# Will this change to a Trainium2 kernel pass its check?

The kernel runs 3 model parts in a row (whispe, codegen350, persimmon) on the 8 cores of one Trainium2 chip. It is written with Tile and Bass and kept as a source tree under src/, which a build step joins into one file. The check builds it, runs it in the instruction-level simulator with the race detector on, and compares the outputs with a reference. The source before the change passes.

## The change

~~~diff
--- a/src/codegen350/loads.py
+++ b/src/codegen350/loads.py
@@ -1,5 +1,5 @@
 from src.common.stream import by_chunk, chunked, gated
-BEHIND = {8: "r_mix0"}
+BEHIND = {8: "r_h1"}
 def loads(K):
     m, w = K.mem, lambda n: K.ins["codegen350_" + n]
     wu, wd = by_chunk(w("w_up")), w("w_down").rearrange("(k p) n -> p k n", p=128)
--- a/src/codegen350/order.py
+++ b/src/codegen350/order.py
@@ -15,14 +15,17 @@
     heads(K, 0)
     K.pool.wait_ge(*quadnorm.arrived(K, 4))
     before.deal(K, 2)
+    for k in (2, 3):
+        fuse.chunk(K, k)
     heads(K, 1)
     before_out.send(K, 0)
     before_out.send(K, 1)
-    for k in (2, 3):
+    for k in (4, 5):
         fuse.upper(K, k)
     ffn.up(K, 1, 0)
     ffn.gelu(K, 1, 0)
-    fuse.upper(K, 4)
+    for k in (6, 7):
+        fuse.upper(K, k)
     K.pe.wait_ge(S.rr, 4)
     K.pe.wait_ge(S.ev, 6)
     K.pe.wait_ge(S.hs, 5)
@@ -33,7 +36,7 @@
     K.act.preload_act_table_set("exp_and_others")
     K.pe.wait_ge(S.ve, 2)
     scores.maxima_row(K, HEADS, 3, 1, on_dve=True)
-    for k in (2, 3, 4):
+    for k in (4, 5, 6, 7):
         fuse.lower(K, k)
     ffn.hidden(K, 1, 0, 0)
     qkv.wait_heads(K)
@@ -56,8 +59,6 @@
             ffn.down(K, 1, n, T)
         ffn.deal(K, 1, n)
     scores.score_half(K, HEADS, 4, 0, 1, banks=(5, 6))
-    for k in (5, 6):
-        fuse.chunk(K, k)
     scores.maxima_row(K, HEADS, 4, 0, on_dve=True)
     softmax.piece(K, HEADS, 4, 0, 0)
     softmax.piece(K, HEADS, 4, 0, 1)
@@ -68,7 +69,6 @@
     softmax.values(K, HEADS, 4, 0, 0)
     softmax.values(K, HEADS, 4, 0, 1)
     ffn.mixed(K, 0)
-    fuse.chunk(K, 7)
     ffn.hidden(K, 0, 0, 0)
     ffn.hidden(K, 0, 0, 1)
     out.add(K, 1)
--- a/src/common/kit.py
+++ b/src/common/kit.py
@@ -8,6 +8,11 @@
         self.tc, self.nc, self.ins, self.outs, self.mem, self.sem = tc, tc.nc, ins, outs, mem, sem
         nc = tc.nc
         self.pe, self.act, self.dve, self.pool, self.sp = nc.tensor, nc.scalar, nc.vector, nc.gpsimd, nc.sync
+        self.dv = 0
+    def settle(self, ins):
+        ins.then_inc(self.sem.dv, 1)
+        self.dv += 1
+        self.dve.wait_ge(self.sem.dv, self.dv)
 def row(vec, first=0, count=None):
     v = vec[first : first + count] if count else vec[:]
     return v.rearrange("(o c) -> o c", o=1)
--- a/src/common/quadnorm.py
+++ b/src/common/quadnorm.py
@@ -1,14 +1,11 @@
 from src.common.exchange import HERE, gather
 from src.common.kit import ALU, BF, EPS
-DV0 = 12
 def chain_bank(K, q):
     return K.mem.bank(7 if q in (0, 2) else 6)
 def read(K, q, src):
     S, st, mv = K.sem, K.mem.stat[:, q, :], K.mem.mv[:, q, :]
-    K.dve.bn_stats(out=st, in_=src).then_inc(S.dv, 1)
-    K.dve.wait_ge(S.dv, DV0 + 4 * q + 1)
-    K.dve.bn_aggr(out=mv, in_=st).then_inc(S.dv, 1)
-    K.dve.wait_ge(S.dv, DV0 + 4 * q + 2)
+    K.settle(K.dve.bn_stats(out=st, in_=src))
+    K.settle(K.dve.bn_aggr(out=mv, in_=st))
     K.dve.scalar_tensor_tensor(out=mv[:, 1:2], in0=mv[:, 0:1], scalar=mv[:, 0:1], in1=mv[:, 1:2], op0=ALU.mult, op1=ALU.add).then_inc(S.cmb, 1)
 def combine(K, q):
     S, m = K.sem, K.mem
@@ -19,16 +16,14 @@
     mom = chain_bank(K, q)[:, 256:258]
     cent, out, var, rstd = m.cent[:, q % 2, :], m.hq[:, q % 2, :], m.var[:, q : q + 1], m.rstd[:, q : q + 1]
     K.dve.wait_ge(S.cmo, q + 1)
-    K.dve.tensor_scalar(out=var, in0=mom[:, 0:1], scalar1=mom[:, 0:1], scalar2=mom[:, 1:2], op0=ALU.mult, op1=ALU.subtract).then_inc(S.dv, 1)
-    K.dve.wait_ge(S.dv, DV0 + 4 * q + 3)
+    K.settle(K.dve.tensor_scalar(out=var, in0=mom[:, 0:1], scalar1=mom[:, 0:1], scalar2=mom[:, 1:2], op0=ALU.mult, op1=ALU.subtract))
     K.dve.tensor_scalar(out=var, in0=var, scalar1=-1.0, scalar2=EPS, op0=ALU.mult, op1=ALU.add).then_inc(S.vr, 1)
     K.pool.wait_ge(S.vr, q + 1)
     K.pool.tensor_tensor(out=rstd, in0=var, in1=m.half[:], op=ALU.pow).then_inc(S.pw, 1)
     if gain is not None:
         if tables:
             K.dve.wait_ge(*tables)
-        K.dve.scalar_tensor_tensor(out=cent, in0=src, scalar=mom[:, 0:1], in1=gain, op0=ALU.subtract, op1=ALU.mult).then_inc(S.dv, 1)
-        K.dve.wait_ge(S.dv, DV0 + 4 * q + 4)
+        K.settle(K.dve.scalar_tensor_tensor(out=cent, in0=src, scalar=mom[:, 0:1], in1=gain, op0=ALU.subtract, op1=ALU.mult))
     K.dve.wait_ge(S.pw, q + 1)
     if q >= 2:
         K.dve.wait_ge(S.tq, q - 1)
--- a/src/persimmon/config.py
+++ b/src/persimmon/config.py
@@ -3,9 +3,10 @@
 NAME = "persimmon_"
 CHUNKS, TILES, PIECES = 8, 8, 4
 DOWN = (2, 3, 4, 5, 6, 7, 0, 1)
+WD = [(k, n) for n in range(2) for k in (2, 4, 6)] + [(2, 2), (4, 2), (0, 0), (0, 1), (6, 2), (0, 2), (2, 3), (4, 3), (6, 3), (0, 3)]
 BLOCK = 5
 TILE0 = 20
-LOADS = [*(f"wu{c + 8 * f}" for c in range(8) for f in range(2)), *(f"wd{k}{n}" for n in range(4) for k in DOWN[::2]), "bd"]
+LOADS = [*(f"wu{c + 8 * f}" for c in range(8) for f in range(2)), *(f"wd{k}{n}" for k, n in WD), "bd"]
 def load(name):
     return len(FIRST) + len(SECOND) + LOADS.index(name)
 
--- a/src/persimmon/loads.py
+++ b/src/persimmon/loads.py
@@ -1,7 +1,7 @@
 from src.common.kit import quarter, row
 from src.common.stream import gated
-from src.persimmon.config import DOWN
-BEHIND = {0: "r_h0", 5: "r_h4", 17: "r_h5"}
+from src.persimmon.config import WD
+BEHIND = {8: "r_h3", 12: "r_h4", 24: "r_h5"}
 def loads(K):
     S, m, w = K.sem, K.mem, lambda n: K.ins["persimmon_" + n]
     wu = w("w_up").rearrange("(f j p u) n -> p (f j) u n", f=2, j=4, u=2)
@@ -9,10 +9,7 @@
     gates = {0: [(S.fu, 8)], 2: [(S.q, 9), (S.tab, 1)], 4: [(S.q, 9)], 6: [(S.zp, 3)]}
     out = [
         *[(m.wu3[:, c], wu[:, c // 2, c % 2]) for low in range(8) for c in (low, low + 8)],
-        *[
-            (m.wd3[:, k : k + 2, quarter(n, 512)], wd[:, k : k + 2, quarter(n, 512)], *gates[k])
-            for n in range(4) for k in DOWN[::2]
-        ],
+        *[(m.wd3[:, k : k + 2, quarter(n, 512)], wd[:, k : k + 2, quarter(n, 512)], *gates[k]) for k, n in WD],
         (m.bd3[:], row(w("b_down")), (S.dn, 12)),
     ]
     return gated(K, out, BEHIND)
--- a/src/whispe/norm_in.py
+++ b/src/whispe/norm_in.py
@@ -7,10 +7,8 @@
     K.dve.wait_ge(*landed(K, load(f"x{i}")))
     for g in range(2):
         ins = K.dve.bn_stats(out=st[:, g, :], in_=m.x[:, i, 512 * g : 512 * g + 512])
-    ins.then_inc(S.dv, 1)
-    K.dve.wait_ge(S.dv, 2 * i + 1)
-    K.dve.bn_aggr(out=mv, in_=st.rearrange("p g s -> p (g s)")).then_inc(S.dv, 1)
-    K.dve.wait_ge(S.dv, 2 * i + 2)
+    K.settle(ins)
+    K.settle(K.dve.bn_aggr(out=mv, in_=st.rearrange("p g s -> p (g s)")))
     K.dve.tensor_scalar(out=rstd, in0=mv[:, 1:2], scalar1=EPS, scalar2=None, op0=ALU.add).then_inc(S.st, 1)
     K.pool.wait_ge(S.st, i + 1)
     K.pool.tensor_tensor(out=rstd, in0=rstd, in1=m.half[:], op=ALU.pow).then_inc(S.pw1, 1)
--- a/src/whispe/order.py
+++ b/src/whispe/order.py
@@ -91,33 +91,28 @@
     for step, *what in steps:
         step(*what)
 def blocks(K):
+    oproj.turn(K, 1)
     K.pe.wait_ge(K.sem.tq4, 2)
-    consts.warm(K, 10, 0)
-    oproj.turn(K, 1)
     consts.warm(K, 5, 0)
     oproj.project(K, 1)
-    consts.warm(K, 14, 0)
+    oproj.turn(K, 2)
+    consts.warm(K, 5, 0)
+    oproj.project(K, 2)
+    quadnorm.combine(K, 1)
+    oproj.finish(K, 1)
     for m in range(4):
         ffn.up(K, 0, m)
         if m == 0:
-            quadnorm.combine(K, 1)
-            oproj.finish(K, 1)
+            quadnorm.combine(K, 2)
+            oproj.finish(K, 2)
+            quadnorm.turn(K, 1, 1)
         if m == 2:
-            quadnorm.turn(K, 1, 1)
-            oproj.turn(K, 2)
-        if m == 3:
-            oproj.project(K, 2)
+            quadnorm.turn(K, 2, 2)
     ffn.down_first(K, 0)
-    quadnorm.combine(K, 2)
-    oproj.finish(K, 2)
     pieces(K, 0)
     deal(K, 0)
     for m in range(4):
         ffn.up(K, 1, m)
-        if m == 0:
-            quadnorm.turn(K, 2, 2)
-        if m % 2:
-            fuse.chunk(K, m // 2)
     tables.widen(K)
     ffn.down_first(K, 1)
     pieces(K, 1)
@@ -134,6 +129,8 @@
             tables.turn(K)
         if m == 2:
             quadnorm.turn(K, 3, 0)
+        if m % 2:
+            fuse.chunk(K, m // 2)
     ffn.down_first(K, 2)
     out.add(K, 1)
     next_norm.read(K, 1)
~~~

## Review

The diff replaces the fixed dv counts in quadnorm.py by K.settle and moves quadnorm.combine, quadnorm.turn and oproj.turn in whispe/order.py, so the same quarter functions now run in a new sequence. Which banks, semaphores and tile halves do read, combine, finish and turn use for each q, and which waits name a fixed count?

~~~text
$ cat -n src/common/quadnorm.py | sed -n '1,70p'
1	from src.common.exchange import HERE, gather
2	from src.common.kit import ALU, BF, EPS
3	DV0 = 12
4	def chain_bank(K, q):
5	    return K.mem.bank(7 if q in (0, 2) else 6)
6	def read(K, q, src):
7	    S, st, mv = K.sem, K.mem.stat[:, q, :], K.mem.mv[:, q, :]
8	    K.dve.bn_stats(out=st, in_=src).then_inc(S.dv, 1)
9	    K.dve.wait_ge(S.dv, DV0 + 4 * q + 1)
10	    K.dve.bn_aggr(out=mv, in_=st).then_inc(S.dv, 1)
11	    K.dve.wait_ge(S.dv, DV0 + 4 * q + 2)
12	    K.dve.scalar_tensor_tensor(out=mv[:, 1:2], in0=mv[:, 0:1], scalar=mv[:, 0:1], in1=mv[:, 1:2], op0=ALU.mult, op1=ALU.add).then_inc(S.cmb, 1)
13	def combine(K, q):
14	    S, m = K.sem, K.mem
15	    K.pe.wait_ge(S.cmb, q + 1)
16	    K.pe.matmul(chain_bank(K, q)[:, 256:258], lhsT=m.quad[:].rearrange("k j t -> k (j t)"), rhs=m.mv[:, q, :], start=True, stop=True).then_inc(S.cmo, 1)
17	def finish(K, q, src, gain=None, bias=None, tables=None):
18	    S, m = K.sem, K.mem
19	    mom = chain_bank(K, q)[:, 256:258]
20	    cent, out, var, rstd = m.cent[:, q % 2, :], m.hq[:, q % 2, :], m.var[:, q : q + 1], m.rstd[:, q : q + 1]
21	    K.dve.wait_ge(S.cmo, q + 1)
22	    K.dve.tensor_scalar(out=var, in0=mom[:, 0:1], scalar1=mom[:, 0:1], scalar2=mom[:, 1:2], op0=ALU.mult, op1=ALU.subtract).then_inc(S.dv, 1)
23	    K.dve.wait_ge(S.dv, DV0 + 4 * q + 3)
24	    K.dve.tensor_scalar(out=var, in0=var, scalar1=-1.0, scalar2=EPS, op0=ALU.mult, op1=ALU.add).then_inc(S.vr, 1)
25	    K.pool.wait_ge(S.vr, q + 1)
26	    K.pool.tensor_tensor(out=rstd, in0=var, in1=m.half[:], op=ALU.pow).then_inc(S.pw, 1)
27	    if gain is not None:
28	        if tables:
29	            K.dve.wait_ge(*tables)
30	        K.dve.scalar_tensor_tensor(out=cent, in0=src, scalar=mom[:, 0:1], in1=gain, op0=ALU.subtract, op1=ALU.mult).then_inc(S.dv, 1)
31	        K.dve.wait_ge(S.dv, DV0 + 4 * q + 4)
32	    K.dve.wait_ge(S.pw, q + 1)
33	    if q >= 2:
34	        K.dve.wait_ge(S.tq, q - 1)
35	    if gain is not None:
36	        K.dve.scalar_tensor_tensor(out=out, in0=cent, scalar=rstd, in1=bias, op0=ALU.mult, op1=ALU.add).then_inc(S.hq, 1)
37	    else:
38	        K.dve.tensor_scalar(out=out, in0=src, scalar1=mom[:, 0:1], scalar2=rstd, op0=ALU.subtract, op1=ALU.mult).then_inc(S.hq, 1)
39	def turn(K, q, slot):
40	    S, m = K.sem, K.mem
41	    out = chain_bank(K, q).bitcast(BF)[:, 640:896]
42	    K.pe.wait_ge(S.hq, q + 1)
43	    for u in range(2):
44	        t = K.pe.transpose(out[:, 128 * u : 128 * u + 128], m.hq[:, q % 2, u:256:2], m.ident[:])
45	    t.then_inc(S.tq, 1)
46	    K.act.wait_ge(S.tq, q + 1)
47	    K.act.copy(out=m.hT[:, q, :], in_=out).then_inc(S.hs, 1)
48	    K.pool.wait_ge(S.hs, q + 1)
49	    gather(K, m.every[:, slot], m.hT[:, q, :], S.r_h[q])
50	def gathered(K, slot, c):
51	    j, u = divmod(c, 2)
52	    at = 32 * (4 * u + j)
53	    return K.mem.every[:, slot, :, at : at + 32]
54	def arrived(K, q):
55	    return K.sem.r_h[q], HERE
~~~

quadnorm.py lines 4 to 5 and 19 put the moments of quarter 2 in bank 7 and of quarter 1 in bank 6; finish reads that bank, and line 34 waits tq. oproj.turn and oproj.project of quarter 2 move ahead of combine 1 in the diff. Which banks do they write, and what guards those banks and their SBUF halves against finish 1?

~~~text
$ cat -n src/whispe/oproj.py | sed -n '1,60p'
1	from src.common import quadnorm
2	from src.common.softmax import mix
3	from src.common.exchange import HERE, deal_tokens
4	from src.common.kit import ALU, BF, quarter, rows_of
5	from src.common.stream import landed
6	from src.whispe.config import HEADS, load
7	def deal_mix(K, b):
8	    S, m = K.sem, K.mem
9	    mix(K, HEADS, b, b)
10	    K.pool.wait_ge(S.mix, b + 1)
11	    deal_tokens(K, m.mixg[:, b], m.mix[:, b], S.r_mix[b])
12	def turn(K, b):
13	    S, m = K.sem, K.mem
14	    out = quadnorm.chain_bank(K, b).bitcast(BF)[:, 640:896]
15	    if b == 0:
16	        K.pe.wait_ge(S.mq, 2)
17	    elif b == 1:
18	        K.pe.wait_ge(S.mix, 3)
19	    else:
20	        K.pe.wait_ge(S.hs, 1)
21	    K.pe.wait_ge(S.r_mix[b], HERE)
22	    for s in range(8):
23	        ins = K.pe.transpose(out[:, 32 * s : 32 * s + 32], m.mixg[:, b, s, :], m.ident[0:32, 0:32])
24	    ins.then_inc(S.mt, 1)
25	    K.dve.wait_ge(S.mt, b + 1)
26	    K.dve.tensor_copy(out=m.mixgT[:, b % 2], in_=out.rearrange("p (s t) -> p s t", s=8)).then_inc(S.mg, 1)
27	def project(K, b):
28	    S, m, out = K.sem, K.mem, quadnorm.chain_bank(K, b)[:, 0:256]
29	    if b == 0:
30	        for j in range(4):
31	            K.dve.wait_ge(*landed(K, load(f"xq{j}")))
32	    K.pe.wait_ge(S.mg, b + 1)
33	    for j in range(4):
34	        K.pe.matmul(out[rows_of(j)], lhsT=m.ones[0:1, 0:32], rhs=m.bo1[0:1, quarter(j)], start=True, stop=False)
35	    for s in range(8):
36	        if b == 0 and s % 2 == 0:
37	            K.pe.wait_ge(*landed(K, load(f"wo{s // 2}")))
38	        for j in range(4):
39	            ins = K.pe.matmul(out[rows_of(j)], lhsT=m.mixgT[:, b % 2, s, :], rhs=m.wo1[:, s, quarter(j)], start=False, stop=s == 7)
40	    ins.then_inc(S.zp, 1)
41	    K.dve.wait_ge(S.zp, b + 1)
42	    K.dve.tensor_tensor(out=m.z[:, b, :], in0=out, in1=m.xq[:, b, :], op=ALU.add).then_inc(S.zc, 1)
43	    K.dve.wait_ge(S.zc, b + 1)
44	    quadnorm.read(K, b, m.z[:, b, :])
45	def finish(K, b):
46	    m = K.mem
47	    quadnorm.finish(K, b, m.z[:, b, :], m.tableq[:, 0, :], m.tableq[:, 1, :], tables=(K.sem.tq4, 2))
~~~

oproj.py line 14 puts turn 2 into bank 7, guarded by hs at line 20, and line 18 gives turn 1 a mix wait of 3 for bank 6; finish at line 47 waits tq4. The diff moves turn 1 ahead of the tq4 wait in whispe/order.py. What stands before blocks, and which calls name banks 6 and 7?

~~~text
$ cat -n src/whispe/order.py | sed -n '1,80p'
1	from src.codegen350 import norm as next_norm
2	from src.codegen350 import tables
3	from src.common import consts, exchange, quadnorm, scores, softmax, vectors
4	from src.persimmon import fuse
5	from src.whispe import ffn, first_scores, norm_in, oproj, out, qkv
6	from src.whispe.config import HEADS
7	def heads(K):
8	    K.act.preload_act_table_set("exp_and_others")
9	    keep_columns = vectors.first_columns(K)
10	    consts.warm(K, 44, 6)
11	    stats(K, 0)
12	    for i in (0, 1):
13	        norm_in.normalize(K, i)
14	        norm_in.turn(K, i)
15	    keep_columns()
16	    consts.warm(K, 12, 6)
17	    stats(K, 1)
18	    norm_in.gain(K, 0)
19	    for i in (2, 3):
20	        norm_in.normalize(K, i)
21	        norm_in.turn(K, i)
22	    stats(K, 2)
23	    qkv.project(K, 0)
24	    norm_in.gain(K, 1)
25	    keep(K, 0)
26	    for i in (4, 5):
27	        norm_in.normalize(K, i)
28	        norm_in.turn(K, i)
29	    qkv.project(K, 1)
30	    norm_in.gain(K, 2)
31	    keep(K, 1)
32	    qkv.project_qk(K, 2)
33	    first_scores.part(K, 0)
34	    qkv.project_v(K, 2)
35	    keep(K, 2)
36	    exchange.hello(K)
37	    K.pe.wait_ge(K.sem.hevv, 4)
38	    first_scores.part(K, 1)
39	    K.pe.wait_ge(K.sem.qe, 9)
40	    K.pe.wait_ge(K.sem.aug, 12)
41	    scores.score_unit(K, HEADS, 1, 1, 0, 0, (K.sem.hev, 20))
42	    scores.score_unit(K, HEADS, 1, 1, 0, 1, (K.sem.mp, 3))
43	    consts.warm(K, 4, 6)
44	    scores.maxima_row(K, HEADS, 0, 0)
45	    vectors.later_vectors(K)
46	    consts.warm(K, 7, 6)
47	def stats(K, b):
48	    for i in (2 * b, 2 * b + 1):
49	        norm_in.stats(K, i)
50	def keep(K, b):
51	    for x in range(3):
52	        qkv.keep(K, b, x)
53	def rounds(K):
54	    S = K.sem
55	    def piece(n):
56	        softmax.piece(K, HEADS, n // 6, n // 6, n % 6)
57	    def values(n):
58	        softmax.values(K, HEADS, n // 6, n // 6, n % 6)
59	    def unit(r, T, h):
60	        scores.score_unit(K, HEADS, r, r, T, h)
61	    def row(r, bank=None):
62	        scores.maxima_row(K, HEADS, r, r, bank=bank)
63	    def mix(b):
64	        if b == 0:
65	            exchange.wait_hello(K)
66	        oproj.deal_mix(K, b)
67	    def norm():
68	        quadnorm.combine(K, 0)
69	        oproj.finish(K, 0)
70	    steps = [
71	        (piece, 0), (piece, 1),
72	        (values, 0), (piece, 2), (unit, 1, 1, 0),
73	        (values, 1), (piece, 3), (unit, 1, 1, 1),
74	        (values, 2), (piece, 4), (unit, 2, 0, 0),
75	        (values, 3), (piece, 5), (K.pe.wait_ge, S.colv, 2), (row, 1, 7),
76	        (values, 4), (values, 5), (mix, 0),
77	        (piece, 6), (piece, 7), (unit, 2, 0, 1),
78	        (piece, 8), (unit, 2, 1, 0), (values, 6),
79	        (values, 7), (piece, 9), (unit, 2, 1, 1),
80	        (values, 8), (piece, 10),
~~~

Row 1 runs in bank 7 at line 75; blocks stands after line 80. The diff hunk begins at line 91. Where do oproj.turn 0, the tq4 producer tables and deal_mix of quarters 1 and 2 stand, and which calls follow in blocks?

~~~text
$ cat -n src/whispe/order.py | sed -n '80,150p'
80	        (values, 8), (piece, 10),
81	        (values, 9), (piece, 11), (oproj.turn, K, 0),
82	        (values, 10), (row, 2), (vectors.quad_tables, K),
83	        (values, 11), (mix, 1), (oproj.project, K, 0),
84	        (piece, 12), (piece, 13),
85	        (piece, 14), (norm,), (values, 12),
86	        (values, 13), (piece, 15),
87	        (values, 14), (piece, 16),
88	        (values, 15), (piece, 17), (quadnorm.turn, K, 0, 0),
89	        (values, 16), (values, 17), (mix, 2),
90	    ]
91	    for step, *what in steps:
92	        step(*what)
93	def blocks(K):
94	    K.pe.wait_ge(K.sem.tq4, 2)
95	    consts.warm(K, 10, 0)
96	    oproj.turn(K, 1)
97	    consts.warm(K, 5, 0)
98	    oproj.project(K, 1)
99	    consts.warm(K, 14, 0)
100	    for m in range(4):
101	        ffn.up(K, 0, m)
102	        if m == 0:
103	            quadnorm.combine(K, 1)
104	            oproj.finish(K, 1)
105	        if m == 2:
106	            quadnorm.turn(K, 1, 1)
107	            oproj.turn(K, 2)
108	        if m == 3:
109	            oproj.project(K, 2)
110	    ffn.down_first(K, 0)
111	    quadnorm.combine(K, 2)
112	    oproj.finish(K, 2)
113	    pieces(K, 0)
114	    deal(K, 0)
115	    for m in range(4):
116	        ffn.up(K, 1, m)
117	        if m == 0:
118	            quadnorm.turn(K, 2, 2)
119	        if m % 2:
120	            fuse.chunk(K, m // 2)
121	    tables.widen(K)
122	    ffn.down_first(K, 1)
123	    pieces(K, 1)
124	    deal(K, 1)
125	    out.add(K, 0)
126	    next_norm.read(K, 0)
127	    for m in range(4):
128	        ffn.up(K, 2, m)
129	        if m == 0:
130	            quadnorm.combine(K, 3)
131	            next_norm.finish(K, 0)
132	            fuse.columns(K)
133	        if m == 1:
134	            tables.turn(K)
135	        if m == 2:
136	            quadnorm.turn(K, 3, 0)
137	    ffn.down_first(K, 2)
138	    out.add(K, 1)
139	    next_norm.read(K, 1)
140	    pieces(K, 2)
141	    quadnorm.combine(K, 4)
142	    next_norm.finish(K, 1)
143	def pieces(K, b):
144	    for n, T in ffn.PIECES:
145	        ffn.down(K, b, n, T)
146	def deal(K, b):
147	    for n in range(2):
148	        ffn.deal(K, b, n)
~~~

order.py lines 81 to 99 show quad_tables and mix 1 before blocks, while line 94 made the processing engine wait tq4 before turn 1 wrote bank 6; the diff lets turn 1 go first. Who increments and waits tq4, mix and dv, and who names banks 6, 7 or 0?

~~~text
$ grep -rnE 'S\.dv\b|sem\.dv\b|tq4|bank\(|S\.(zp|fu|mix|zc)\b|sem\.(zp|fu|mix)\b|banks?=' src
src/common/arena.py:65:    def bank(self, i, n=1):
src/common/consts.py:40:        K.pe.matmul(K.mem.bank(bank)[:, 0:128], lhsT=K.mem.ident[:], rhs=K.mem.ident[:], start=True, stop=True)
src/common/vectors.py:17:    out = K.mem.bank(7).bitcast(BF)
src/common/vectors.py:33:        K.pe.matmul(m.bank(a)[:, 0:256], lhsT=m.spread[rows_of(a)][0:4], rhs=m.vecq[rows_of(a)][0:4], start=True, stop=True).then_inc(S.tp4, 1)
src/common/vectors.py:36:        K.act.copy(out=m.tableq[:, a : a + 2, :], in_=m.bank(a, 2).rearrange("p (a c) -> p a c", a=2)[:, :, 0:256]).then_inc(S.tq4, 1)
src/common/fold.py:4:    S, m, out = K.sem, K.mem, K.mem.bank(6)[:, 0:256]
src/common/fold.py:19:    K.dve.tensor_tensor(out=m.y[:, f, :], in0=m.bank(6)[:, 0:256], in1=residual, op=ALU.add).then_inc(S.yq, 1)
src/common/quadnorm.py:4:def chain_bank(K, q):
src/common/quadnorm.py:5:    return K.mem.bank(7 if q in (0, 2) else 6)
src/common/quadnorm.py:8:    K.dve.bn_stats(out=st, in_=src).then_inc(S.dv, 1)
src/common/quadnorm.py:9:    K.dve.wait_ge(S.dv, DV0 + 4 * q + 1)
src/common/quadnorm.py:10:    K.dve.bn_aggr(out=mv, in_=st).then_inc(S.dv, 1)
src/common/quadnorm.py:11:    K.dve.wait_ge(S.dv, DV0 + 4 * q + 2)
src/common/quadnorm.py:16:    K.pe.matmul(chain_bank(K, q)[:, 256:258], lhsT=m.quad[:].rearrange("k j t -> k (j t)"), rhs=m.mv[:, q, :], start=True, stop=True).then_inc(S.cmo, 1)
src/common/quadnorm.py:19:    mom = chain_bank(K, q)[:, 256:258]
src/common/quadnorm.py:22:    K.dve.tensor_scalar(out=var, in0=mom[:, 0:1], scalar1=mom[:, 0:1], scalar2=mom[:, 1:2], op0=ALU.mult, op1=ALU.subtract).then_inc(S.dv, 1)
src/common/quadnorm.py:23:    K.dve.wait_ge(S.dv, DV0 + 4 * q + 3)
src/common/quadnorm.py:30:        K.dve.scalar_tensor_tensor(out=cent, in0=src, scalar=mom[:, 0:1], in1=gain, op0=ALU.subtract, op1=ALU.mult).then_inc(S.dv, 1)
src/common/quadnorm.py:31:        K.dve.wait_ge(S.dv, DV0 + 4 * q + 4)
src/common/quadnorm.py:41:    out = chain_bank(K, q).bitcast(BF)[:, 640:896]
src/common/ffn.py:4:    return K.mem.bank(t % 4 // 2)[:, 256 * (t % 2) : 256 * (t % 2) + 256]
src/common/ffn.py:6:    return K.mem.bank(d - 14 if d in (14, 15) else 2 + d % 4)
src/common/scores.py:2:def score_half(K, A, r, b, T, banks=None, after=None):
src/common/scores.py:6:    out = [m.bank(banks[h], 2 if A.keys > 512 else 1) for h in range(2)]
src/common/scores.py:26:    q0, out = 256 * b + 128 * T, m.bank(A.score_banks[h], 2)
src/common/scores.py:34:def maxima_row(K, A, r, b, bank=None, on_dve=False):
src/common/scores.py:36:    out = m.bank(4 + n % 2 if bank is None else bank).bitcast(BF)[64:65, 0:512]
src/common/sems.py:10:    small col colv tab tp4 tq4
src/common/softmax.py:5:    bank = m.bank(4 + n % 2)
src/common/softmax.py:24:    bank = m.bank(A.mix_bank)
src/common/softmax.py:27:        K.pe.wait_ge(S.mix, r)
src/common/softmax.py:41:    rows = m.bank(A.mix_bank)[:, 0:260].rearrange("q (g c) -> q g c", g=4)
src/common/softmax.py:46:    K.dve.tensor_tensor(out=out, in0=rows[:, :, 0:64], in1=m.rsum[:].unsqueeze(2).broadcast_to([128, 4, 64]), op=ALU.mult).then_inc(S.mix, 1)
src/whispe/config.py:4:HEADS = Attention(keys=768, causal=False, piece0={0: 0, 1: 6, 2: 12}, score_banks=(0, 2), mix_bank=6)
src/whispe/norm_in.py:10:    ins.then_inc(S.dv, 1)
src/whispe/norm_in.py:11:    K.dve.wait_ge(S.dv, 2 * i + 1)
src/whispe/norm_in.py:12:    K.dve.bn_aggr(out=mv, in_=st.rearrange("p g s -> p (g s)")).then_inc(S.dv, 1)
src/whispe/norm_in.py:13:    K.dve.wait_ge(S.dv, 2 * i + 2)
src/whispe/norm_in.py:23:    return K.mem.bank(2 * (b % 2), 2).bitcast(BF).rearrange("p (c t) -> p c t", c=8)
src/whispe/order.py:61:    def row(r, bank=None):
(74 lines in all)
~~~

vectors.py 33 to 36 use banks 0 to 3 for the tables, softmax.py 24 with config 4 puts the mix in bank 6, which mix 3 guards, so turn 1 keeps its guard; 34 hits stayed unprinted, so the list is not complete. The diff changes BEHIND and persimmon's load order. How does gated issue loads, on which queue, and what does landed count?

~~~text
$ grep -rnE '^|$' src/common/stream.py
1:from src.common.exchange import HERE
2:from src.common.sems import RING
3:def stream(K, first, loads, depth=RING):
4:    ring = K.sem.ring
5:    for k, (dst, src, *gates) in enumerate(loads, first):
6:        for gate in gates:
7:            K.sp.wait_ge(*gate)
8:        if k >= RING:
9:            K.sp.wait_ge(ring[k % RING], 16 * (k // RING))
10:        if k >= depth and depth < RING:
11:            K.sp.wait_ge(ring[(k - depth) % RING], 16 * ((k - depth) // RING + 1))
12:        K.sp.dma_start(out=dst, in_=src).then_inc(ring[k % RING], 16)
13:def gated(K, loads, behind):
14:    for at, name in behind.items():
15:        loads[at] = (*loads[at], (getattr(K.sem, name), HERE))
16:    return loads
17:def landed(K, k):
18:    return K.sem.ring[k % RING], 16 * (k // RING + 1)
19:def by_chunk(ap):
20:    return ap.rearrange("(j p u) n -> p j u n", j=4, u=2)
21:def chunked(t):
22:    return t.rearrange("p (j u) n -> p j u n", u=2)
~~~

stream.py lines 5 to 12 put loads on the SP queue in order, with line 15 appending the BEHIND gate to one load only, so removing index 0 removes its r_h0 wait. With wu3 and wd3 as destinations, where does arena.py place memory, and who lies under wu3, wd3, mixgT, cent, hq and z?

~~~text
$ cat -n src/common/arena.py | sed -n '1,80p'
1	from math import prod
2	from concourse import mybir
3	from src.common.kit import BF, F32
4	BASE, TOP = 16512, 229344
5	def lay(at, *rows):
6	    plan = {}
7	    for name, shape, dtype in rows:
8	        plan[name] = (shape, dtype, at)
9	        at += (prod(shape[1:]) * (4 if dtype == F32 else 2) + 31) // 32 * 32
10	    return plan, at
11	A, END_A = lay(
12	    BASE,
13	    ("x", [128, 6, 1024], BF), ("h1", [128, 8, 768], BF),
14	    ("wq1", [128, 8, 128], BF), ("wk1", [128, 8, 128], BF), ("wv1", [128, 8, 128], BF),
15	    ("bv1", [1, 128], BF), ("bo1", [1, 1024], BF),
16	)
17	A2, _ = lay(BASE, ("tmp3", [128, 4, 1024], BF), ("wide", [128, 2, 4, 128], BF))
18	A3, END_A3 = lay(BASE, ("wd3", [128, 8, 2048], BF))
19	B, END_B = lay(END_A, ("wo1", [128, 8, 1024], BF), ("wu1", [128, 8, 512], BF), ("wd1", [128, 4, 1024], BF))
20	B2, END_B2 = lay(
21	    END_A,
22	    ("w3", [128, 8, 1024], BF),
23	    ("turn_q", [128, 2, 256], BF), ("turn_1", [128, 2, 256], F32), ("turn_2", [128, 2, 256], F32), ("turn_v", [128, 256], BF),
24	    ("relu3", [128, 4, 256], F32), ("bd3", [1, 2048], BF), ("brow", [128, 1024], BF),
25	)
26	C, END_C = lay(
27	    END_B,
28	    ("wq2", [128, 8, 128], BF), ("wk2", [128, 8, 128], BF), ("wv2", [128, 8, 128], BF),
29	    ("wo2", [128, 1024], BF), ("wu2", [128, 8, 512], BF), ("wd2", [128, 4, 1024], BF),
30	)
31	D, END_D = lay(END_C, ("wu3", [128, 16, 1024], BF))
32	E, END_E = lay(
33	    END_D,
34	    ("ident", [128, 128], BF), ("ones", [128, 128], BF), ("sel", [128, 2, 32], BF),
35	    ("quad", [128, 4, 32], F32), ("mask_qk", [128, 128], BF), ("mask_kq", [128, 128], BF),
36	    ("swap", [128, 128], BF), ("s16", [128, 16], F32), ("s32", [128, 32], F32), ("half", [128, 1], F32),
37	    ("veca", [9, 256], BF), ("vecb", [24, 256], BF), ("cola", [128, 4, 9], F32), ("colb", [128, 4, 24], F32),
38	    ("bd12", [33, 1024], BF),
39	    ("vecq", [128, 256], BF), ("spread", [128, 128], BF), ("tableq", [128, 4, 256], BF),
40	    ("cos", [128, 512], BF), ("sin", [128, 512], BF), ("rcos", [128, 4, 16], BF), ("rsin", [128, 4, 16], BF),
41	    ("stat1", [128, 6, 2, 6], F32), ("mv1", [128, 6, 2], F32), ("rstd1", [128, 6], F32),
42	    ("qn", [128, 768], BF), ("kn", [128, 768], BF), ("qa", [128, 2, 768], BF), ("ka", [128, 2, 768], BF), ("v", [128, 6, 2, 65], BF),
43	    ("mcol", [128, 2, 4], BF), ("mpart", [128, 2, 2], BF), ("pT", [128, 4, 2, 256], BF), ("rsum", [128, 4], F32),
44	    ("mix", [128, 5, 2, 128], BF), ("mixT", [128, 2, 256], BF), ("mixg", [32, 3, 8, 128], BF), ("mixgT", [128, 2, 8, 32], BF), ("xq", [128, 3, 256], BF), ("z", [128, 3, 256], F32),
45	    ("stat", [128, 6, 6], F32), ("mv", [128, 6, 2], F32), ("var", [128, 6], F32), ("rstd", [128, 6], F32),
46	    ("cent", [128, 2, 256], F32), ("hq", [128, 2, 256], BF), ("hT", [128, 6, 256], BF),
47	    ("every", [128, 3, 8, 256], BF), ("hid", [128, 2, 4, 256], BF), ("part", [128, 2, 2, 1024], BF), ("pe", [128, 3, 2, 1024], BF),
48	    ("y", [128, 5, 256], BF), ("y3", [128, 4, 128], BF),
49	)
50	E1, _ = lay(E["mixg"][2], ("bcol", [128, 16, 32], BF), ("bup3", [128, 8], F32))
51	PRELUDE = ("s16", "s32")
52	assert A3["wd3"][2] + 6 * 4096 <= A["wq1"][2]
53	assert END_A3 <= END_A and END_B2 <= END_B and END_E <= TOP, (END_A3 - END_A, END_B2 - END_B, END_E - TOP)
54	class Arena:
55	    def __init__(self, nc, stack):
56	        stack.enter_context(nc.sbuf_tensor("arena", [128, TOP - BASE], mybir.dt.uint8))
57	        self.psum = stack.enter_context(nc.psum_tensor("banks", [128, 8 * 512], F32))
58	        self.placed = []
59	        for plan in (A, A2, A3, B, B2, C, D, E, E1):
60	            for name, (shape, dtype, at) in plan.items():
61	                t = nc.alloc_sbuf_tensor_at(name, shape, dtype, offset=at)
62	                setattr(self, name, t)
63	                if name not in PRELUDE:
64	                    self.placed.append(t)
65	    def bank(self, i, n=1):
66	        return self.psum[:, 512 * i : 512 * (i + n)]
~~~

arena.py lines 17 to 18 put tmp3 and wide under wd3, with wu3 alone in region D at line 31, and line 50 puts bcol over mixg. The diff reorders upper, lower and chunk of fuse so that four uppers stand before any of their lowers. What slots, banks and counts does fuse use?

~~~text
$ cat -n src/persimmon/fuse.py | sed -n '1,70p'
1	from src.common.kit import ACT, ALU
2	from src.common.stream import landed
3	from src.persimmon.config import load
4	GAIN, BIAS, UP = 8, 16, 4
5	def upper(K, c):
6	    S, m = K.sem, K.mem
7	    j, u = divmod(c, 2)
8	    K.act.wait_ge(*landed(K, load(f"wu{8 + c}")))
9	    if c >= 4:
10	        K.act.wait_ge(S.fu, c - 3)
11	    K.act.activation(out=m.tmp3[:, c % 4, :], in_=m.wu3[:, 8 + c, :], func=ACT.Copy, scale=m.colb[:, u, GAIN + 4 + j : GAIN + 5 + j]).then_inc(S.fa, 1)
12	def lower(K, c):
13	    S, m = K.sem, K.mem
14	    j, u = divmod(c, 2)
15	    K.dve.wait_ge(*landed(K, load(f"wu{c}")))
16	    if c == 0:
17	        K.dve.wait_ge(S.zp, 3)
18	    K.dve.wait_ge(S.fa, c + 1)
19	    g0 = m.colb[:, u, GAIN + j : GAIN + j + 1]
20	    K.dve.scalar_tensor_tensor(out=m.w3[:, c, :], in0=m.wu3[:, c, :], scalar=g0, in1=m.tmp3[:, c % 4, :], op0=ALU.mult, op1=ALU.add).then_inc(S.fu, 1)
21	def chunk(K, c):
22	    upper(K, c)
23	    lower(K, c)
24	def columns(K):
25	    m = K.mem
26	    src = m.colb[:, 0:2, BIAS : BIAS + 8].rearrange("p u r -> p r u").unsqueeze(3).broadcast_to([128, 8, 2, 32])
27	    K.dve.tensor_copy(out=m.bcol[:].rearrange("p (r u) x -> p r u x", u=2), in_=src).then_inc(K.sem.bc, 1)
28	def bias_rows(K):
29	    S, m = K.sem, K.mem
30	    K.pe.wait_ge(S.bc, 1)
31	    K.pe.wait_ge(S.ea, 8)
32	    K.pe.wait_ge(S.ev, 8)
33	    for n in range(2):
34	        for s in range(4):
35	            for g in range(4):
36	                c = 4 * s + g
37	                if n == 0:
38	                    K.pe.wait_ge(*landed(K, load(f"wu{c}")))
39	                ins = K.pe.matmul(
40	                    m.bank(n)[32 * g : 32 * g + 32], lhsT=m.bcol[:, c, :], rhs=m.wu3[:, c, 512 * n : 512 * n + 512], start=s == 0, stop=s == 3
41	                )
42	        ins.then_inc(S.br, 1)
43	    for n in range(2):
44	        K.act.wait_ge(S.br, n + 1)
45	        K.act.copy(out=m.brow[:, 512 * n : 512 * n + 512], in_=m.bank(n)).then_inc(S.be, 1)
46	def bias_sum(K):
47	    S, m, out = K.sem, K.mem, K.mem.bank(7)[:, 0:8]
48	    K.pe.wait_ge(S.be, 2)
49	    for t in range(8):
50	        ins = K.pe.matmul(out[:, t : t + 1], lhsT=m.brow[:, 128 * t : 128 * t + 128], rhs=m.ones[:, 0:1], start=True, stop=True)
51	    ins.then_inc(S.bs, 1)
52	    K.dve.wait_ge(S.bs, 1)
53	    up = m.colb[:, 2:4, UP : UP + 4].rearrange("p v r -> p r v")
54	    K.dve.scalar_tensor_tensor(
55	        out=m.bup3[:].rearrange("p (r v) -> p r v", v=2), in0=out.rearrange("p (r v) -> p r v", v=2), scalar=1.0 / 32, in1=up, op0=ALU.mult, op1=ALU.add
56	    ).then_inc(S.bu, 1)
~~~

fuse.py line 10 makes upper 4 to 7 wait fu 1 to 4, which chunks 0 to 3 supply, and line 17 makes only lower 0 wait zp 3. Still open are unprinted dv users, the fu and fa waits elsewhere, and the readers of reordered wd3 loads. Who else increments or waits these, and how many kit objects share dv?

~~~text
$ grep -rnE '\.dv\b|\.f[ua]\b|K\(|Kit\(|class |wd3|tmp3|BEHIND|DV0|DOWN\b|load\(f.wd|\.q, 9|\.tab, 1|\.q, 1|\.tab, |\.half' src
src/main.py:19:        K = Kit(tc, ins, outs, Arena(nc, stack), Sems(tc))
src/common/kit.py:6:class Kit:
src/common/arena.py:17:A2, _ = lay(BASE, ("tmp3", [128, 4, 1024], BF), ("wide", [128, 2, 4, 128], BF))
src/common/arena.py:18:A3, END_A3 = lay(BASE, ("wd3", [128, 8, 2048], BF))
src/common/arena.py:52:assert A3["wd3"][2] + 6 * 4096 <= A["wq1"][2]
src/common/arena.py:54:class Arena:
src/common/consts.py:7:    nc.vector.memset(m.half[:], -0.5)
src/common/quadnorm.py:3:DV0 = 12
src/common/quadnorm.py:8:    K.dve.bn_stats(out=st, in_=src).then_inc(S.dv, 1)
src/common/quadnorm.py:9:    K.dve.wait_ge(S.dv, DV0 + 4 * q + 1)
src/common/quadnorm.py:10:    K.dve.bn_aggr(out=mv, in_=st).then_inc(S.dv, 1)
src/common/quadnorm.py:11:    K.dve.wait_ge(S.dv, DV0 + 4 * q + 2)
src/common/quadnorm.py:22:    K.dve.tensor_scalar(out=var, in0=mom[:, 0:1], scalar1=mom[:, 0:1], scalar2=mom[:, 1:2], op0=ALU.mult, op1=ALU.subtract).then_inc(S.dv, 1)
src/common/quadnorm.py:23:    K.dve.wait_ge(S.dv, DV0 + 4 * q + 3)
src/common/quadnorm.py:26:    K.pool.tensor_tensor(out=rstd, in0=var, in1=m.half[:], op=ALU.pow).then_inc(S.pw, 1)
src/common/quadnorm.py:30:        K.dve.scalar_tensor_tensor(out=cent, in0=src, scalar=mom[:, 0:1], in1=gain, op0=ALU.subtract, op1=ALU.mult).then_inc(S.dv, 1)
src/common/quadnorm.py:31:        K.dve.wait_ge(S.dv, DV0 + 4 * q + 4)
src/common/sems.py:26:class Sems:
src/common/heads.py:3:class Attention:
src/whispe/norm_in.py:10:    ins.then_inc(S.dv, 1)
src/whispe/norm_in.py:11:    K.dve.wait_ge(S.dv, 2 * i + 1)
src/whispe/norm_in.py:12:    K.dve.bn_aggr(out=mv, in_=st.rearrange("p g s -> p (g s)")).then_inc(S.dv, 1)
src/whispe/norm_in.py:13:    K.dve.wait_ge(S.dv, 2 * i + 2)
src/whispe/norm_in.py:16:    K.pool.tensor_tensor(out=rstd, in0=rstd, in1=m.half[:], op=ALU.pow).then_inc(S.pw1, 1)
src/whispe/qkv.py:22:        ins.then_inc(S.q, 1)
src/whispe/qkv.py:33:    ins.then_inc(S.q, 1)
src/persimmon/fuse.py:10:        K.act.wait_ge(S.fu, c - 3)
src/persimmon/fuse.py:11:    K.act.activation(out=m.tmp3[:, c % 4, :], in_=m.wu3[:, 8 + c, :], func=ACT.Copy, scale=m.colb[:, u, GAIN + 4 + j : GAIN + 5 + j]).then_inc(S.fa, 1)
src/persimmon/fuse.py:18:    K.dve.wait_ge(S.fa, c + 1)
src/persimmon/fuse.py:20:    K.dve.scalar_tensor_tensor(out=m.w3[:, c, :], in0=m.wu3[:, c, :], scalar=g0, in1=m.tmp3[:, c % 4, :], op0=ALU.mult, op1=ALU.add).then_inc(S.fu, 1)
src/persimmon/config.py:5:DOWN = (2, 3, 4, 5, 6, 7, 0, 1)
src/persimmon/config.py:8:LOADS = [*(f"wu{c + 8 * f}" for c in range(8) for f in range(2)), *(f"wd{k}{n}" for n in range(4) for k in DOWN[::2]), "bd"]
src/persimmon/ffn.py:5:from src.persimmon.config import BLOCK, CHUNKS, DOWN, TILE0, load
src/persimmon/ffn.py:11:        K.pe.wait_ge(K.sem.fu, CHUNKS)
src/persimmon/ffn.py:30:        for k in DOWN[4 * half : 4 * half + 4 : 2]:
src/persimmon/ffn.py:31:            K.pe.wait_ge(*landed(K, load(f"wd{k}{n}")))
src/persimmon/ffn.py:38:    return [(hid(K)[:, k, :], K.mem.wd3[:, k, :]) for k in DOWN]
src/persimmon/loads.py:3:from src.persimmon.config import DOWN
src/persimmon/loads.py:4:BEHIND = {0: "r_h0", 5: "r_h4", 17: "r_h5"}
src/persimmon/loads.py:9:    gates = {0: [(S.fu, 8)], 2: [(S.q, 9), (S.tab, 1)], 4: [(S.q, 9)], 6: [(S.zp, 3)]}
(52 lines in all)
~~~

main.py line 19 builds one Kit and the printed dv lines sit in norm_in.py and quadnorm.py (12 hits unprinted); persimmon/ffn.py lines 30 to 31 wait each wd load by name. Still open is the codegen350 queue, where the diff moves index 8 behind r_h1: which load is it, and what gates stand around it on SP?

~~~text
$ cat -n src/codegen350/loads.py | sed -n '1,40p'
1	from src.common.stream import by_chunk, chunked, gated
2	BEHIND = {8: "r_mix0"}
3	def loads(K):
4	    m, w = K.mem, lambda n: K.ins["codegen350_" + n]
5	    wu, wd = by_chunk(w("w_up")), w("w_down").rearrange("(k p) n -> p k n", p=128)
6	    out = [
7	        *[(chunked(t[:]), by_chunk(w(n))) for t, n in ((m.wq2, "w_q"), (m.wk2, "w_k"), (m.wv2, "w_v"))],
8	        (m.wo2[:], w("w_o")[:, :]),
9	        *[(chunked(m.wu2[:])[:, j], wu[:, j]) for j in range(4)],
10	        *[(m.wd2[:, k], wd[:, k]) for k in range(4)],
11	    ]
12	    return gated(K, out, BEHIND)
~~~

Lines 6 to 12 make index 8 the first wd2 piece, and wd2 lies in region C of arena.py beside wq2, wk2, wv2, wo2 and wu2, with no tile placed over it. Open is the Pool queue: gather of quarter 2 now precedes deal(K, 0) of blocks. Do gather and the deals share counts in exchange.py?

~~~text
$ cat -n src/common/exchange.py | sed -n '1,70p'
1	from concourse.libnrt import dma_engine_bitmask_d2d
2	from concourse.replica_groups import get_cc_xor_peer_info
3	from src.common.kit import CORES
4	HERE, PLACED, SENT = 16, 64, 16
5	def hello(K):
6	    K.pool.remote_sem_update_broadcast(K.sem.hello, K.sem.sent, bir_kernel_barrier=CORES)
7	def wait_hello(K):
8	    K.pool.wait_ge(K.sem.hello, HERE)
9	def credit(K, sem):
10	    K.pool.remote_sem_update_broadcast(sem, K.sem.sent)
11	def _send(K, dst, src, arrival, sent, **pattern):
12	    K.pool.remote_dma_broadcast_einops(dst, src, remote_sem=arrival, local_sem=sent, **pattern)
13	def gather(K, dst, src, arrival):
14	    _send(K, dst, src, arrival, K.sem.sent, repeat="R p f -> S p R f")
15	def deal_tokens(K, dst, src, arrival):
16	    _send(K, dst, src, arrival, K.sem.sent, rearrange="R (S p) T c -> S (T p) R c")
17	def deal_rows(K, dst, src, arrival, sent):
18	    _send(K, dst, src, arrival, sent, rearrange="R (S p) T f -> S (R p) T f")
19	def place_rows(K, dst, src, arrival):
20	    rows = dst.rearrange("(R t) (j c) -> R j t c", R=8, j=4)
21	    for arm in K.nc.gpsimd.switch_core_id(n=128):
22	        rank = arm.logical % 8
23	        to = get_cc_xor_peer_info(arm.logical, rank, node_id_4=arm.node_id_4)
24	        K.pool.remote_dma(
25	            rows[rank], src, remote_sem=arrival, local_sem=K.sem.sent_y, pid=to.peer_pid, routing_id=to.peer_routing_id, dma_engine_mask=dma_engine_bitmask_d2d()
26	        )
27	        if rank:
28	            K.pool.nop().then_inc(arrival, PLACED)
~~~

exchange.py lines 14 and 16 give gather and deal_tokens one shared sent semaphore, and the diff keeps gather 2 behind gather 1 and the three deal_mix calls; no arrival is shared in those lines. Open are waits on sent anywhere, dv waits outside the printed hits, and other readers of hs, tq, fu or r_h. Which lines wait on them, with which counts?

~~~text
$ grep -rnE 'wait_ge\([A-Za-z.]*\.(sent[a-z_]*|hs|fu|fa|tab|dv|tq|zc)\b|r_h|arrived|sent_?[a-z]* |sem\.sent|\(S\.sent' src
src/schedule.py:27:    K.sp.wait_ge(*quadnorm.arrived(K, 5))
src/schedule.py:31:    K.pool.wait_ge(S.sent, 15 * SENT)
src/schedule.py:32:    K.pool.wait_ge(S.sent_y, 9 * 8)
src/schedule.py:33:    K.pool.wait_ge(S.sent_p0, 6 * SENT)
src/schedule.py:34:    K.pool.wait_ge(S.sent_p1, 4 * SENT)
src/common/fold.py:7:        K.pe.wait_ge(S.hs, f + 3 if f < 3 else f + 2)
src/common/quadnorm.py:9:    K.dve.wait_ge(S.dv, DV0 + 4 * q + 1)
src/common/quadnorm.py:11:    K.dve.wait_ge(S.dv, DV0 + 4 * q + 2)
src/common/quadnorm.py:23:    K.dve.wait_ge(S.dv, DV0 + 4 * q + 3)
src/common/quadnorm.py:31:        K.dve.wait_ge(S.dv, DV0 + 4 * q + 4)
src/common/quadnorm.py:34:        K.dve.wait_ge(S.tq, q - 1)
src/common/quadnorm.py:46:    K.act.wait_ge(S.tq, q + 1)
src/common/quadnorm.py:48:    K.pool.wait_ge(S.hs, q + 1)
src/common/quadnorm.py:49:    gather(K, m.every[:, slot], m.hT[:, q, :], S.r_h[q])
src/common/quadnorm.py:54:def arrived(K, q):
src/common/quadnorm.py:55:    return K.sem.r_h[q], HERE
src/common/exchange.py:6:    K.pool.remote_sem_update_broadcast(K.sem.hello, K.sem.sent, bir_kernel_barrier=CORES)
src/common/exchange.py:10:    K.pool.remote_sem_update_broadcast(sem, K.sem.sent)
src/common/exchange.py:14:    _send(K, dst, src, arrival, K.sem.sent, repeat="R p f -> S p R f")
src/common/exchange.py:16:    _send(K, dst, src, arrival, K.sem.sent, rearrange="R (S p) T c -> S (T p) R c")
src/common/exchange.py:25:            rows[rank], src, remote_sem=arrival, local_sem=K.sem.sent_y, pid=to.peer_pid, routing_id=to.peer_routing_id, dma_engine_mask=dma_engine_bitmask_d2d()
src/common/sems.py:14:    sent sent_p0 sent_p1 sent_y got0 got0b got1 got20 got21 got22 got23 fin
src/common/sems.py:19:    r_h0 r_h1 r_h2 r_h3 r_h4 r_h5
src/common/sems.py:35:        self.r_h = [getattr(self, f"r_h{q}") for q in range(6)]
src/whispe/norm_in.py:11:    K.dve.wait_ge(S.dv, 2 * i + 1)
src/whispe/norm_in.py:13:    K.dve.wait_ge(S.dv, 2 * i + 2)
src/whispe/ffn.py:7:        K.pe.wait_ge(*quadnorm.arrived(K, b))
src/whispe/ffn.py:34:    sent = [(S.sent_p0, 32)] if b == 2 and n == 0 else []
src/whispe/ffn.py:38:    ffn.deal(K, b, n, mem.pe[:, b, :, half], mem.part[:, b % 2, :, half], S.r_p[b][n], (S.sent_p0, S.sent_p1)[b % 2])
src/whispe/out.py:5:    K.dve.wait_ge(K.sem.zc, b + 1)
src/whispe/oproj.py:20:        K.pe.wait_ge(S.hs, 1)
src/whispe/oproj.py:43:    K.dve.wait_ge(S.zc, b + 1)
src/persimmon/fuse.py:10:        K.act.wait_ge(S.fu, c - 3)
src/persimmon/fuse.py:18:    K.dve.wait_ge(S.fa, c + 1)
src/persimmon/order.py:7:    K.pe.wait_ge(K.sem.hs, 6)
src/persimmon/ffn.py:11:        K.pe.wait_ge(K.sem.fu, CHUNKS)
src/persimmon/ffn.py:12:        K.pe.wait_ge(*quadnorm.arrived(K, 5))
src/persimmon/ffn.py:46:    sent = [(S.sent_p0, 96), (S.sent_p1, 64)] if n == 0 else []
src/persimmon/loads.py:4:BEHIND = {0: "r_h0", 5: "r_h4", 17: "r_h5"}
src/persimmon/out.py:11:        K.pe.wait_ge(S.hs, 6)
(49 lines in all)
~~~

The listing shows sent waited at schedule.py 31 on a total of 15 * SENT, and fold.py 7 writing its hs count as f + 3 for f below 3; 9 of 49 hits stayed unprinted, so dv users in codegen350 are not excluded. whispe/ffn.py bank use, tab producers and the middle of codegen350/order.py stay unread. Does the changed kernel pass?

## Verdict

1. The change reorders whispe's quarter norms, fuse chunks and loads, and replaces fixed dv counts by settle.
2. dv: one Kit (main.py 19) counts increments in emission order, and DVE waits after each. read 1, read 2, finish 1, finish 2 no longer need 4q offsets. Unprinted codegen350 hits leave a small open risk.
3. Bank 6: turn 1 loses only its place after tq4; the tables use banks 0 to 3 (vectors.py 33-36), and mix 3 (oproj.py 18) still guards the mix bank. Bank 7: turn 2 waits hs 1, after ACT copied quarter 0. Later users in whispe/ffn.py are unread: open, weighed low.
4. hq and cent alternate by q % 2; finish 2 waits tq 1, raised by turn 0.
5. fuse: upper 4 to 7 wait fu 1 to 4 (fuse.py 10), raised by lowers 0 to 3, which all stand ahead of those uppers: chunks 2 and 3 move earlier, chunks 0 and 1 later. This closes the tmp3 overwrite and the ACT/DVE cycle.
6. SP: chunks 0 to 3 need indices 0 to 7, ahead of r_h3; upper 4 and 5 need r_h3, 6 and 7 need r_h4, which old upper 2 already needed (index 5). codegen350 index 8 is wd2, in region C with no tile over it; wu3 is alone in D.
7. wd3: every (k, n) appears once, keeps its gate by k, and persimmon/ffn.py 31 waits by name. Without r_h5, indices 17 to 23 rest on q 9, tab and zp 3.
8. The heaviest risk, a cycle through SP, comes out clear. Likely passes.

Forecast: passes.

## The check

~~~text
tile_stack_whispe_codegen350_persimmon.py: 40 modules, 1502 lines
Relative error of output 0 in the simulator: 3.332e-03
Relative error of output 1 in the simulator: 4.742e-03
Relative error of output 2 in the simulator: 5.692e-03
1 passed
~~~

## What the pass rests on

The check passed with errors of 3.332e-03, 4.742e-03 and 5.692e-03, so the review's answer held. The reorder puts read 2 ahead of finish 1, which the old fixed dv counts did not allow for; settle counts in emission order instead. If read waits on the old count again, does the vector engine stop at quarter 2?

The old count in read assumed four increments per earlier quarter. Before read 2, dv holds 12 from norm_in, 4 from quarter 0 and 2 from read 1, so 18; bn_stats of quarter 2 makes it 19, while the old count asks for 12 + 4 * 2 + 1 = 21. The missing two come from finish 1, behind that wait on the same DVE queue, so the kernel should deadlock.

~~~diff
--- a/src/common/quadnorm.py
+++ b/src/common/quadnorm.py
@@ -5,6 +5,7 @@
 def read(K, q, src):
     S, st, mv = K.sem, K.mem.stat[:, q, :], K.mem.mv[:, q, :]
     K.settle(K.dve.bn_stats(out=st, in_=src))
+    K.dve.wait_ge(S.dv, 12 + 4 * q + 1)
     K.settle(K.dve.bn_aggr(out=mv, in_=st))
     K.dve.scalar_tensor_tensor(out=mv[:, 1:2], in0=mv[:, 0:1], scalar=mv[:, 0:1], in1=mv[:, 1:2], op0=ALU.mult, op1=ALU.add).then_inc(S.cmb, 1)
 def combine(K, q):
~~~

Deadlock: the run likely stops with DVE waiting for dv to reach 21 while it holds 19, and other engines waiting behind it; no comparison of outputs should be reached.

~~~text
tile_stack_whispe_codegen350_persimmon.py: 40 modules, 1503 lines
E   concourse.bass_interp.DeadlockException: Deadlock detected!
Core 7 deadlocked waiting for Sem189 (r_h1), sem=0 is_ge 16 in I-282
Core 7 deadlocked waiting for Sem139 (tq), sem=1 is_ge 2 in I-1363
Core 7 deadlocked waiting for Sem136 (vr), sem=1 is_ge 2 in I-1327
Core 7 deadlocked waiting for Sem134 (cmb), sem=2 is_ge 3 in I-1346
Core 7 deadlocked waiting for Sem133 (dv), sem=19 is_ge 21 in I-1317
(cores stuck: [0, 1, 2, 3, 4, 5, 6, 7]; every core's waits and its program are in check.log)
1 failed
~~~

## Why

The reorder in src/whispe/order.py emits oproj.project for quarter 2, and with it quadnorm.read, ahead of oproj.finish for quarter 1. Each dv wait in settle asks for the increments that Kit has emitted so far, so read of quarter 2 needs none from finish of quarter 1. The try kept settle and added one old count to read: all eight cores stopped, and core 7 showed dv at 19 against 21, with further waits on cmb, vr, tq and r_h1. This bears out the part settle plays in the reorder; the runs do not isolate the fuse, wd3 or BEHIND changes. In these runs and in the source before, dv waits held where the increments they counted stood ahead on the DVE queue, and the wait that failed counted two that stood behind it.

Read before the verdict: src/common/quadnorm.py:1-70, src/whispe/oproj.py:1-60, src/whispe/order.py:1-80, src/whispe/order.py:80-150, src/common/arena.py:1-80, src/persimmon/fuse.py:1-70, src/codegen350/loads.py:1-40, src/common/exchange.py:1-70.
